# Will this change to a Trainium2 kernel pass its check?

The kernel runs 3 model parts in a row (gemma, jetmoe, whisper) on the 8 cores of one Trainium2 chip. It is written with Tile and Bass and kept as a source tree under src/, which a build step joins into one file. The check builds it, runs it in the instruction-level simulator with the race detector on, and compares the outputs with a reference. The source before the change passes.

## The change

~~~diff
--- a/src/common/arena.py
+++ b/src/common/arena.py
@@ -15,7 +15,6 @@
     def place(self, name, shape, dtype, at):
         size = product(shape[1:]) * BYTES[dtype]
         assert 0 <= at and at + size <= SBUF_BYTES and at % 32 == 0, (name, at, size)
-        print("PLACE", name, at, size)
         return self.sbuf.tile(list(shape), dtype, name=name, offset=at)
     def bank(self, name, shape, dtype, bank):
         size = product(shape[1:]) * BYTES[dtype]
--- /dev/null
+++ b/src/jetmoe/ahead.py
@@ -0,0 +1,88 @@
+from src.common.base import ALU, BF16, I32, N_CORES, P, ts
+from src.common.evacuate import copy
+from src.common.matmul import accumulate, turn
+from src.jetmoe.config import AHEAD, DSL, E, FIRST, GROUPS, NEXT_D, REST, UA
+def make_spread(k):
+    pool, at = k.nc.gpsimd, k.space.used["early"]
+    index = k.tile("early", "row_index", [E + 1, P], I32)
+    k.gate_of = k.tile("early", "gate_of", [P, P], at=at)
+    pool.iota(index[:].rearrange("p (e r) -> p e r", e=E), pattern=[[0, E], [1, P // E]], base=0, channel_multiplier=0)
+    k.spread = k.tile("early", "spread", [E + 1, P])
+    pool.tensor_scalar(k.spread[:], index[:], -1.0, None, ALU.mult)
+    block = k.spread[0:E, :]
+    pool.memset(block, 1.0)
+    pool.affine_select(
+        out=block, in_=block, pattern=[[1, P]], compare_op=ALU.is_ge, fill=0.0, base=0, channel_multiplier=-(P // E)
+    )
+    pool.affine_select(
+        out=block, in_=block, pattern=[[-1, P]], compare_op=ALU.is_ge, fill=0.0, base=P // E - 1,
+        channel_multiplier=P // E,
+    )
+def fill_table(k):
+    k.table = k.tile("late", "table", [E + 1, 2, P])
+    for n, (name, last) in enumerate((("slots", 1.0), ("gates", 0.0))):
+        k.nc.vector.memset(k.table[:, n, :], last)
+        k.nc.vector.tensor_copy(k.table[0:E, n, :], k.routing[name])
+def weigh_ahead(k):
+    ps = k.bank(4, [P, 2, P])
+    k.nc.tensor.matmul(
+        ps[:].rearrange("p a t -> p (a t)"), k.spread[:], k.table[:].rearrange("p a t -> p (a t)"), start=True, stop=True
+    )
+    copy(k.nc, "vector", k.gate_of[:], ps[:, 1, :])
+    for u in range(UA):
+        k.nc.vector.scalar_tensor_tensor(
+            k.weigh_ahead[:, u, :], ps[:, 0, :], 16.0 * u, k.gate_of[:], ALU.is_equal, ALU.mult
+        )
+def turn_rest(k, bank):
+    first, n = GROUPS[-1]
+    def products():
+        ps = k.bank(bank(), [AHEAD, n, P], BF16)
+        blocks = [k.ahead_cut[:, first + a, :] for a in range(n)]
+        k.last = turn(k.nc, [ps[:, a, :] for a in range(n)], blocks, k.const.ident)
+        return lambda: copy(k.nc, "scalar", k.ahead_send[1][:].rearrange("p (n c) -> p n c", c=P), ps[:])
+    return products
+def send_ahead(k, i, lane):
+    return k.ex.scatter(
+        k.ahead_recv[i][:], k.ahead_send[i][:], "R (u r) (S f) -> S (R r) u f", sizes=dict(u=UA), announce=False,
+        lane=lane,
+    )
+def split_columns(rank):
+    lo, hi, parts = rank * DSL, (rank + 1) * DSL, []
+    for owner in range(N_CORES):
+        for first, n, at in ((owner * FIRST, FIRST, 0), (NEXT_D + owner * REST, REST, FIRST)):
+            a, b = max(lo, first), min(hi, first + n)
+            if a < b:
+                parts.append((owner, slice(a - first + at, b - first + at), slice(a - lo, b - lo)))
+    return parts
+SPLIT_ENGINES = {
+    (0, 0): 4, (0, 1): 4, (1, 1): 2, (1, 2): 4, (1, 3): 2, (2, 3): 4, (2, 4): 4, (3, 4): 2, (3, 5): 4, (3, 6): 2,
+    (4, 6): 4, (4, 7): 4, (5, 0): 4, (5, 1): 2, (5, 2): 2, (6, 2): 2, (6, 3): 2, (6, 4): 2, (6, 5): 2, (7, 5): 2,
+    (7, 6): 2, (7, 7): 4,
+}
+def send_shared(k):
+    def moves(rank):
+        return [(to, [(k.s_ahead[:, there], k.s_send[:, 0, here])]) for to, there, here in split_columns(rank)]
+    return k.ex.route(moves, SPLIT_ENGINES, [k.s_ahead[:]], lane=False)
+def turned_pairs(k, m, tokens):
+    ident = k.const.ident[0:tokens, 0:tokens]
+    here = [(of[0:tokens, m:FIRST:2], ident) for of in (k.x_ahead, k.s_ahead)]
+    return here, [(k.ahead_recv[0][:, u, m::2], k.weigh_ahead[:, u, 0:tokens]) for u in range(UA)]
+def sum_ahead(k, bank):
+    def unit(i):
+        def products():
+            at, n = (0, FIRST) if i == 0 else (FIRST, REST)
+            ps = k.bank(bank(), [P, n])
+            pairs = [(k.const.ident[:], of[:, at : at + n]) for of in (k.x_ahead, k.s_ahead)]
+            pairs += [(k.weigh_ahead[:, u, :], k.ahead_recv[i][:, u, :]) for u in range(UA)]
+            k.last = accumulate(k.nc, ps[:], pairs)
+            return lambda: copy(k.nc, "scalar", k.ahead_out[:, at : at + n], ps[:])
+        return products
+    return [unit(i) for i in range(2)]
+def collect_ahead(k):
+    def pieces(rank):
+        return [
+            (k.y[:, 0, ts(rank, FIRST)], k.ahead_out[:, 0:FIRST]),
+            (k.y[:, 0, NEXT_D + rank * REST : NEXT_D + (rank + 1) * REST], k.ahead_out[:, FIRST:DSL]),
+        ]
+    k.ex_root.root(pieces, [k.y[:]], own=True, wait=False)
+
--- a/src/jetmoe/down.py
+++ b/src/jetmoe/down.py
@@ -42,7 +42,7 @@
         return
     nc, b = k.nc, CUT_BANKS[g][name]
     at, n = DOWN_BANKS[b]
-    getattr(nc, name).wait_ge(p.full[g], 1)
+    getattr(nc, name).wait_ge(p.full[g], 2)
     for c in range(N_CORES):
         src = bank_view(k.ps[b], n)[:, :, bass.ds(k.start_of[c], WIN)].rearrange("p a (u r) -> p a u r", u=2)
         dst = k.yw[:, at : at + n, :, c, :]
--- /dev/null
+++ b/src/whisper/fold.py
@@ -0,0 +1,42 @@
+from src.common.base import ALU, F32, ts
+from src.common.evacuate import copy, split_in_two
+from src.common.matmul import accumulate
+from src.common.norms import rsqrt_by_log, shared_moments, variance
+from src.whisper.config import CW, EPS, NK, T
+class Fold:
+    def __init__(self, k, name, tile, weights, bias):
+        self.k, self.name, self.tile, self.weights, self.bias = k, name, tile, weights, bias
+        self.width = CW * len(weights)
+    def products(self, i, gains, role):
+        if i == 0:
+            self.ps = self.k.bank(role, [2, self.width])
+        pairs = [(gains[:, a, :], self.weights[i][:, a, :]) for a in range(NK)]
+        pairs.append((self.k.second[:], self.bias[:, ts(i, CW)]))
+        self.k.last = accumulate(self.k.nc, self.ps[:, ts(i, CW)], pairs)
+    def split(self):
+        rows = self.tile(self.name + "_rows", [2, self.width], F32)
+        copy(self.k.nc, "vector", rows[:], self.ps[:])
+        self.terms = self.tile(self.name + "_terms", [2, 2, self.width])
+        split_in_two(self.k.nc, self.terms[:, 0, :], self.terms[:, 1, :], rows[:])
+    def spread(self, role):
+        k = self.k
+        self.gb = self.tile(self.name + "_gb", [T, 2, self.width], F32)
+        for n in range(2):
+            ps = k.bank(role, [T, self.width], turn=n)
+            accumulate(k.nc, ps[:], [(k.row_of[:, n, :], self.terms[:, part, :]) for part in range(2)])
+            copy(k.nc, "scalar", self.gb[:, n, :], ps[:])
+    def moments(self, shares):
+        st = self.tile(self.name + "_tot", [T, 4], F32)
+        self.nmean = shared_moments(self.k.nc, st, shares)
+        self.rstd = self.tile(self.name + "_rstd", [T, 1], F32)[:]
+        rsqrt_by_log(self.k.nc, self.rstd, variance(self.k.nc, st, EPS))
+    def apply(self, out, ps, first, n):
+        nc, cols = self.k.nc, slice(first * CW, (first + n) * CW)
+        tmp = self.tile(f"{self.name}_tmp{first}", [T, n * CW], F32)
+        nc.vector.scalar_tensor_tensor(
+            out=tmp[:], in0=self.gb[:, 0, cols], scalar=self.nmean, in1=ps, op0=ALU.mult, op1=ALU.add
+        )
+        nc.vector.scalar_tensor_tensor(
+            out=out, in0=tmp[:], scalar=self.rstd, in1=self.gb[:, 1, cols], op0=ALU.mult, op1=ALU.add
+        )
+
~~~

## Review

The diff raises the wait on p.full[g] in src/jetmoe/down.py from 1 to 2, and it adds two new files and drops one print. This look reads around that hunk: where is p.full created, who increments it and by how much, and what does the cut that waits on it read and write?

~~~text
$ cat -n src/jetmoe/down.py | sed -n '1,75p'
1	import concourse.bass as bass
2	from src.common.base import BF16, N_CORES, P, ts
3	from src.common.evacuate import copy
4	from src.common.matmul import multiply_used, turn
5	from src.common.plan import CUT_BANKS, DOWN_BANKS, TURN_BANKS
6	from src.jetmoe.config import (
7	    BATCHES, COMPLETE, DOWN, GROUPS, in_batch, N_GROUPS, N_PIECES, NF, PER_BANK, SEND_BEHIND, SPENT_FROM, WIN,
8	)
9	from src.jetmoe.plan import bank_view, block_place
10	def down_place(blk):
11	    return next((b, blk - first) for b, (first, n) in enumerate(DOWN_BANKS) if first <= blk < first + n)
12	def down_matmul(k, w, fb, blk):
13	    b, slot = down_place(blk)
14	    return multiply_used(
15	        k.nc, block_place(k.ps[b], slot), w, k.hid[:, fb, :], k.shape_reg, whole=fb == 0,
16	        start=fb == 0 and slot == 0, stop=fb == NF - 1,
17	    )
18	def down_order(n):
19	    _, rows, col, cols = DOWN[n]
20	    groups = [GROUPS[g] for g in range(N_GROUPS) if COMPLETE[g] == n]
21	    spans = [range(first - col, first - col + count) for first, count in groups] or [range(cols)]
22	    return [(a, c) for span in spans for a in range(rows) for c in span]
23	def down_pieces(k, p, pieces):
24	    seen = 0
25	    for n in pieces:
26	        row, _, col, cols = DOWN[n]
27	        piece = k.ring.take(k.nc.tensor, 2 * N_PIECES + n)
28	        order = down_order(n)
29	        ends = {sum(GROUPS[g]) - 1: p.full[g] for g in range(N_GROUPS) if COMPLETE[g] == n}
30	        for a, c in order:
31	            fb, blk = row + a, col + c
32	            need = max(down_place(blk)[0], fb // PER_BANK) + 1
33	            if n <= COMPLETE[0] and need > seen:
34	                k.nc.tensor.wait_ge(p.upped, need)
35	                seen = need
36	            mm = down_matmul(k, piece[:, ts(a * cols + c, P)], fb, blk)
37	            sems = [ends[blk]] if fb == NF - 1 and blk in ends else []
38	            done = [p.spent] if n >= SPENT_FROM else [p.spent, k.ring.freed]
39	            p.signal(mm, *(sems + done * ((a, c) == order[-1])))
40	def cut_windows(k, p, g, name):
41	    if name not in CUT_BANKS[g]:
42	        return
43	    nc, b = k.nc, CUT_BANKS[g][name]
44	    at, n = DOWN_BANKS[b]
45	    getattr(nc, name).wait_ge(p.full[g], 1)
46	    for c in range(N_CORES):
47	        src = bank_view(k.ps[b], n)[:, :, bass.ds(k.start_of[c], WIN)].rearrange("p a (u r) -> p a u r", u=2)
48	        dst = k.yw[:, at : at + n, :, c, :]
49	        last = copy(nc, name, dst, src)
50	    last.then_inc(p.cut[g], 1)
51	def turn_windows(k, p, g):
52	    nc = k.nc
53	    first, n = GROUPS[g]
54	    nc.tensor.wait_ge(p.cut[g], len(CUT_BANKS[g]))
55	    if g and TURN_BANKS[g] == TURN_BANKS[g - 1]:
56	        nc.tensor.wait_ge(p.rows[g - 1], 2)
57	    for u, b in enumerate(TURN_BANKS[g]):
58	        tb = k.ps[b][:].bitcast(BF16)
59	        blocks = [k.yw[:, first + a, u].rearrange("p s r -> p (s r)") for a in range(n)]
60	        turn(nc, [tb[:, ts(a, P)] for a in range(n)], blocks, k.const.ident, raises=(p, [p.turned[g]]))
61	def copy_rows(k, p, g, name):
62	    nc = k.nc
63	    _, n = GROUPS[g]
64	    u = 0 if name == "vector" else 1
65	    getattr(nc, name).wait_ge(p.turned[g], u + 1)
66	    i, at = in_batch(g)
67	    src, dst = k.ps[TURN_BANKS[g][u]][:].bitcast(BF16)[:, 0 : n * P], k.y_send[i][:, u, at : at + n * P]
68	    copy(nc, name, dst, src).then_inc(p.rows[g], 1)
69	def rows_done(k, p):
70	    done = {(p.rows[groups[-1]], 2): [k.y_send[i]] for i, groups in enumerate(BATCHES)}
71	    done[p.rows[N_GROUPS - 1], 2] += [k.yw, k.const.ident, k.hid, *k.ps]
72	    for n in range(SPENT_FROM, len(DOWN)):
73	        done[p.spent, n + 1] = k.ring.holding(2 * N_PIECES + n, 2 * N_PIECES + n)
74	    return done
75	def down_section(k, p):
~~~

Lines 29, 37 and 39 of src/jetmoe/down.py answer it: p.signal raises p.full[g] with the last matmul of each group, by an amount not shown; line 45 waits, then lines 47 to 49 copy PSUM to k.yw. From these names, this look finds every other use of full and the definitions of signal and multiply_used. By how much does p.signal raise, and who else touches full?

~~~text
$ grep -rnE '\bfull\b|def signal|def multiply_used|def raises|\.signal\(' src
src/jetmoe/down.py:29:        ends = {sum(GROUPS[g]) - 1: p.full[g] for g in range(N_GROUPS) if COMPLETE[g] == n}
src/jetmoe/down.py:39:            p.signal(mm, *(sems + done * ((a, c) == order[-1])))
src/jetmoe/down.py:45:    getattr(nc, name).wait_ge(p.full[g], 1)
src/jetmoe/plan.py:47:        for name in ("full", "cut", "turned"):
src/whisper/project.py:57:    full = k.tile("work", name + "f", [80, 2, T], F32)
src/whisper/project.py:59:        nc.vector.tensor_tensor(out=full[:, m, :], in0=yps[m][:], in1=final_res[:, m, :], op=ALU.add)
src/whisper/project.py:60:    return full
src/whisper/cross_query.py:9:    full = k.tile("work", "cqrows", [2, CW], F32)
src/whisper/cross_query.py:10:    k.last = multiply_out(k, "vector", full[:], "cq_rows", [*pairs, (k.second[:], k.b_cq[:])])
src/whisper/cross_query.py:12:    split_in_two(nc, k.cq_rows[:, 0, :], k.cq_rows[:, 1, :], full[:])
src/common/sections.py:16:    def signal(self, instruction, *sems):
src/common/stream.py:58:        self.signals.signal(instruction, *sems, *([] if self.left[piece] else [self.ring.freed]))
src/common/matmul.py:8:            raises[0].signal(last, *(raises[1] if n == len(pairs) - 1 else ()))
src/common/matmul.py:16:def multiply_used(nc, out, lhsT, rhs, register, whole, **how):
src/common/matmul.py:25:            raises[0].signal(last, *(raises[1] if n == len(outs) - 1 else ()))
src/build.py:3:The modules import each other as usual, by full path: "from src.common.arena import place", "from src.common import arena".
src/build.py:53:                sys.exit(f"{path_of(name)}:{n.lineno}: import src modules at the top of the file, by full path")
~~~

Line 16 of src/common/sections.py defines signal, line 47 of src/jetmoe/plan.py names full, and lines 29 and 45 of src/jetmoe/down.py are the uses of p.full in the list; the amount is still not shown. This look reads sections.py. How much does signal add per semaphore, and can one increment count differ between instructions?

~~~text
$ cat -n src/common/sections.py | sed -n '1,60p'
1	class Sections:
2	    def __init__(self, tc):
3	        self.tc, self.held = tc, {}
4	    def listed(self, kind, n):
5	        held = self.held.setdefault(kind, [])
6	        while len(held) < n:
7	            held.append(self.tc.alloc_semaphore(f"{kind}{len(held)}"))
8	        return held[:n]
9	    def counted(self, name, kind, n):
10	        return Section(self.tc, name, self.listed(kind, n))
11	    def timed(self, name, done):
12	        return self.tc.tile_critical(name=name, done={at: [tile[:] for tile in tiles] for at, tiles in done.items()})
13	class Signals:
14	    def __init__(self):
15	        self.owed = []
16	    def signal(self, instruction, *sems):
17	        queue = [*self.owed, *sems]
18	        if queue:
19	            instruction.then_inc(queue[0], 1)
20	        self.owed = queue[1:]
21	class Section:
22	    def __init__(self, tc, name, sems):
23	        self.tc, self.name, self.sems, self.done = tc, name, sems, {}
24	        self.count = [0] * len(sems)
25	    def __enter__(self):
26	        self.guard = self.tc.tile_critical(name=self.name, done=self.done)
27	        self.marker = self.guard.__enter__()
28	        return self
29	    def __exit__(self, *error):
30	        return self.guard.__exit__(*error)
31	    def mark(self, instruction, n, tiles=(), by=1):
32	        instruction.then_inc(self.sems[n], by)
33	        self.count[n] += by
34	        at = self.sems[n], self.count[n]
35	        self.done.setdefault(at, []).extend(tile[:] for tile in tiles)
36	        return at
37	    def wait(self, engine, *marks):
38	        for sem, value in marks:
39	            engine.wait_ge(sem, value)
~~~

Lines 16 to 20 of src/common/sections.py show signal adding 1 per listed semaphore, one semaphore per instruction, the rest owed to later ones; so one listing gives one increment. Line 8 hands out the same held semaphores per kind. Line 47 of src/jetmoe/plan.py, from the earlier list, names full: is each full[g] its own semaphore, and could another section raise or clear it?

~~~text
$ cat -n src/jetmoe/plan.py | sed -n '1,75p'
1	from functools import partial
2	from src.common.base import F32, N_CORES, P
3	from src.common.sections import Signals
4	from src.common.stream import Ring
5	from src.jetmoe.config import (
6	    batch_width, BATCHES, CAP, D, DSL, E, FSJ, FSL, N_BANKS, N_GROUPS, ND, NEXT_D, NF, OWN, PIECE, RING, STRIDE, T,
7	    TB,
8	)
9	MINE1 = 16384
10	KEEP_JUNK = 16384
11	def place_tiles(k):
12	    lay, batches = partial(k.space.lay, k), range(len(BATCHES))
13	    lay("xT", xT=[P, ND, T])
14	    lay("ws", ws=[P, 2, ND, FSL])
15	    k.free("xT", "ws")
16	    lay("x", F32, sg=[P, NF, CAP])
17	    k.free("x")
18	    lay("x", y=[P, TB, D])
19	    lay("xT", hid=[P, NF, CAP], yw=[P, ND, 2, N_CORES, 16])
20	    k.y_send = [k.tile("ws", f"y_send{i}", [P, 2, batch_width(i)]) for i in batches]
21	    lay("rows", hT=[P, ND, CAP], hsT=[P, 2, T], hs_last=[P, FSL])
22	    lay("keep", sx=[P, D])
23	    lay("keep", F32, sg_s=[P, FSL], sg_last=[P, FSL])
24	    lay("keep", hs=(2, [P, FSL]), s_send=[P, TB, DSL], wsd=[P, FSJ, DSL])
25	    k.junk = k.tile("keep", "junk", [P, D], at=KEEP_JUNK)
26	    lay("early", gates=[P, TB, E])
27	    k.ring = Ring(k.tc, [k.tile("ring", f"ring{i}", [P, PIECE]) for i in range(RING)])
28	    lay("hs_all", hs_all=[P, FSJ, T])
29	    lay("next", x_next=[P, NEXT_D])
30	    k.y_recv = [k.tile("recv", f"y_recv{i}", [P, 2, batch_width(i)]) for i in batches]
31	    k.mine = [
32	        k.tile(region, f"mine{i}", [OWN, batch_width(i)], at=at)
33	        for i, (region, at) in enumerate((("mine0", 0), ("x", MINE1), ("mine2", 0)))
34	    ]
35	    k.ps = [k.bank(i, [P, 512]) for i in range(N_BANKS)]
36	    k.pipe, k.sums = Pipeline(k), {}
37	def block_place(bank, slot):
38	    return bank[:, slot * STRIDE : slot * STRIDE + CAP]
39	def bank_view(bank, n, at=0, width=CAP):
40	    return bank[:, 0 : n * STRIDE].rearrange("p (a s) -> p a s", s=STRIDE)[:, :, at : at + width]
41	class Pipeline(Signals):
42	    def __init__(self, k):
43	        super().__init__()
44	        alloc = k.tc.alloc_semaphore
45	        for name in ("blocks", "gated", "upped", "filled", "taken"):
46	            setattr(self, name, alloc(name))
47	        for name in ("full", "cut", "turned"):
48	            setattr(self, name, [alloc(f"{name}{g}") for g in range(N_GROUPS)])
49	        steps = k.sections.listed("step", 5 + N_GROUPS)
50	        self.started, self.tile3, self.summed, self.sent, self.spent, *self.rows = steps
~~~

Line 29 of src/jetmoe/down.py keys ends by COMPLETE and GROUPS, and lines 12 to 39 use DOWN, NF and down_pieces, whose values and callers those lines did not show. This look follows those names. How many pieces satisfy COMPLETE[g] == n for one g, and how often is each piece issued?

~~~text
$ grep -rnE '\b(COMPLETE|GROUPS|N_GROUPS|DOWN|NF|SPENT_FROM|down_pieces|cut_windows|Plan|UP_GROUPS)\b' src/jetmoe
src/jetmoe/down.py:7:    BATCHES, COMPLETE, DOWN, GROUPS, in_batch, N_GROUPS, N_PIECES, NF, PER_BANK, SEND_BEHIND, SPENT_FROM, WIN,
src/jetmoe/down.py:16:        start=fb == 0 and slot == 0, stop=fb == NF - 1,
src/jetmoe/down.py:19:    _, rows, col, cols = DOWN[n]
src/jetmoe/down.py:20:    groups = [GROUPS[g] for g in range(N_GROUPS) if COMPLETE[g] == n]
src/jetmoe/down.py:23:def down_pieces(k, p, pieces):
src/jetmoe/down.py:26:        row, _, col, cols = DOWN[n]
src/jetmoe/down.py:29:        ends = {sum(GROUPS[g]) - 1: p.full[g] for g in range(N_GROUPS) if COMPLETE[g] == n}
src/jetmoe/down.py:33:            if n <= COMPLETE[0] and need > seen:
src/jetmoe/down.py:37:            sems = [ends[blk]] if fb == NF - 1 and blk in ends else []
src/jetmoe/down.py:38:            done = [p.spent] if n >= SPENT_FROM else [p.spent, k.ring.freed]
src/jetmoe/down.py:40:def cut_windows(k, p, g, name):
src/jetmoe/down.py:53:    first, n = GROUPS[g]
src/jetmoe/down.py:63:    _, n = GROUPS[g]
src/jetmoe/down.py:71:    done[p.rows[N_GROUPS - 1], 2] += [k.yw, k.const.ident, k.hid, *k.ps]
src/jetmoe/down.py:72:    for n in range(SPENT_FROM, len(DOWN)):
src/jetmoe/down.py:79:            down_pieces(k, p, range(done, COMPLETE[g] + 3))
src/jetmoe/down.py:81:            done = COMPLETE[g] + 3
src/jetmoe/down.py:82:        down_pieces(k, p, range(done, len(DOWN)))
src/jetmoe/down.py:87:                cut_windows(k, p, g, name)
src/jetmoe/down.py:90:                cut_windows(k, p, g, name)
src/jetmoe/config.py:9:NF = F // P
src/jetmoe/config.py:27:GROUPS = ((0, 6), (6, 6), (12, 2), (14, 2))
src/jetmoe/config.py:28:N_GROUPS = len(GROUPS)
src/jetmoe/config.py:30:DOWN = (
src/jetmoe/config.py:36:SPENT_FROM = len(DOWN) - RING
src/jetmoe/config.py:37:RING_PARTS = (0, 2, 6, RING, 2 * N_PIECES + len(DOWN))
src/jetmoe/config.py:39:COMPLETE = (9, 11, 14, 14)
src/jetmoe/config.py:40:SEND_BEHIND = COMPLETE[1]
src/jetmoe/config.py:44:    first, (last, n) = GROUPS[BATCHES[i][0]][0], GROUPS[BATCHES[i][-1]]
src/jetmoe/config.py:50:    return i, GROUPS[g][0] * P - batch_columns(i).start
src/jetmoe/fallback.py:11:from src.jetmoe.config import batch_columns, CAP, D, E, EPS, N_BANKS, ND, NF, OWN, T, TB, WIN
src/jetmoe/fallback.py:36:        self.w = tile("w", "w", [P, NF * 512])
src/jetmoe/fallback.py:40:        self.hid = tile("hid", "hid", [P, NF, P])
src/jetmoe/fallback.py:68:    with k.tc.For_i(0, NF // n, 1) as f:
src/jetmoe/fallback.py:86:        w = s.w[:].rearrange("p (f d) -> p f d", f=NF)
src/jetmoe/fallback.py:89:        accumulate(nc, ps, [(s.hid[:, f, :], w[:, f, :]) for f in range(NF)])
src/jetmoe/plan.py:6:    batch_width, BATCHES, CAP, D, DSL, E, FSJ, FSL, N_BANKS, N_GROUPS, ND, NEXT_D, NF, OWN, PIECE, RING, STRIDE, T,
src/jetmoe/plan.py:16:    lay("x", F32, sg=[P, NF, CAP])
src/jetmoe/plan.py:19:    lay("xT", hid=[P, NF, CAP], yw=[P, ND, 2, N_CORES, 16])
src/jetmoe/plan.py:48:            setattr(self, name, [alloc(f"{name}{g}") for g in range(N_GROUPS)])
(60 lines in all)
~~~

Line 48 of plan.py allocates one semaphore per group, named with its number; config.py lines 27 and 39 show four groups and COMPLETE 9, 11, 14, 14; down_pieces is called at down.py lines 79 and 82. This look reads from line 75: are the ranges passed there disjoint, and which engines issue down_pieces, cut_windows and turn_windows, in what order?

~~~text
$ cat -n src/jetmoe/down.py | sed -n '75,110p'
75	def down_section(k, p):
76	    with k.sections.timed("down", rows_done(k, p)):
77	        done = 0
78	        for g in range(2):
79	            down_pieces(k, p, range(done, COMPLETE[g] + 3))
80	            turn_windows(k, p, g)
81	            done = COMPLETE[g] + 3
82	        down_pieces(k, p, range(done, len(DOWN)))
83	        for g in (2, 3):
84	            turn_windows(k, p, g)
85	        for name in ("vector", "scalar"):
86	            for g in (0, 1):
87	                cut_windows(k, p, g, name)
88	                copy_rows(k, p, g, name)
89	            for g in (2, 3):
90	                cut_windows(k, p, g, name)
91	            for g in (2, 3):
92	                copy_rows(k, p, g, name)
93	        k.nc.gpsimd.wait_ge(p.spent, SEND_BEHIND)
~~~

Lines 7, 19, 26 and 37 of down.py depend on DOWN, NF, GROUPS and COMPLETE, and the list pointed to config.py lines 9, 27, 30 and 39, but the DOWN rows were cut off. This look reads the table. Which pieces reach the last fb, and do their columns hold the last block of each group exactly once?

~~~text
$ cat -n src/jetmoe/config.py | sed -n '1,56p'
1	from src.common.base import cut, EIGHT, N_CORES, P
2	T = 512
3	TB = T // P
4	D = 2048
5	NEXT_D = 1280
6	ND = D // P
7	E = 8
8	F = 2816
9	NF = F // P
10	FS = 1408
11	FSL = FS // N_CORES
12	FSA, FSB = P, FSL - P
13	OWN = T // N_CORES
14	EPS = 1e-5
15	CAP = 168
16	WIN = 32
17	STRIDE = 170
18	PER_BANK = 3
19	N_BANKS = 8
20	UNIT = 2048
21	PIECE = 2 * UNIT
22	N_PIECES = ND * F // PIECE
23	BLOCKS_PER_PIECE = PIECE // P
24	RING = 11
25	UP_START = 10
26	BLOCKS_BEFORE = 11
27	GROUPS = ((0, 6), (6, 6), (12, 2), (14, 2))
28	N_GROUPS = len(GROUPS)
29	BATCHES = ((0,), (1,), (2, 3))
30	DOWN = (
31	    [(r, 2, 0, 16) for r in range(0, 16, 2)]
32	    + [(16, 3, 0, 6), (19, 3, 0, 6)]
33	    + [(16, 3, 6, 6), (19, 3, 6, 6)]
34	    + [(16, 3, 12, 4), (19, 2, 12, 4), (21, 1, 12, 4)]
35	)
36	SPENT_FROM = len(DOWN) - RING
37	RING_PARTS = (0, 2, 6, RING, 2 * N_PIECES + len(DOWN))
38	BESIDE = dict(dmas=4, flight=6)
39	COMPLETE = (9, 11, 14, 14)
40	SEND_BEHIND = COMPLETE[1]
41	FSJ = FSL // 16
42	DSL = D // N_CORES
43	def batch_columns(i):
44	    first, (last, n) = GROUPS[BATCHES[i][0]][0], GROUPS[BATCHES[i][-1]]
45	    return slice(first * P, (last + n) * P)
46	def batch_width(i):
47	    return batch_columns(i).stop - batch_columns(i).start
48	def in_batch(g):
49	    i = next(i for i, groups in enumerate(BATCHES) if g in groups)
50	    return i, GROUPS[g][0] * P - batch_columns(i).start
51	def input_shard_spec():
52	    return {
53	        **cut("w_gate w_up w_down", EIGHT, None, None),
54	        **cut("w_sg w_su w_sd", None, EIGHT),
55	    }
~~~

The list of signal calls pointed to src/common/matmul.py lines 8, 16 and 25; down.py line 36 takes mm from down_matmul, which returns the result of multiply_used at line 14, and line 39 signals on it, while the number of instructions behind mm is not shown. This look reads the function. Does mm stand for one instruction, and can its increment run twice or go to another semaphore?

~~~text
$ cat -n src/common/matmul.py | sed -n '1,40p'
1	from src.common.base import BF16, P
2	from src.common.evacuate import copy
3	def accumulate(nc, out, pairs, start=True, stop=True, raises=None, **how):
4	    pairs = list(pairs)
5	    for n, (lhsT, rhs) in enumerate(pairs):
6	        last = nc.tensor.matmul(out, lhsT, rhs, start=start and n == 0, stop=stop and n == len(pairs) - 1, **how)
7	        if raises is not None:
8	            raises[0].signal(last, *(raises[1] if n == len(pairs) - 1 else ()))
9	    return last
10	def accumulate_in_parts(nc, out, pairs, cuts):
11	    pairs, last = list(pairs), None
12	    for n, (lhsT, rhs) in enumerate(pairs):
13	        if n in cuts:
14	            yield last
15	        last = nc.tensor.matmul(out, lhsT, rhs, start=n == 0, stop=n == len(pairs) - 1)
16	def multiply_used(nc, out, lhsT, rhs, register, whole, **how):
17	    if not whole:
18	        out, rhs = out.shape_from_register(register), rhs.shape_from_register(register)
19	    return nc.tensor.matmul(out, lhsT, rhs, skip_group_check=True, **how)
20	def turn(nc, outs, blocks, ident, raises=None):
21	    for n, (out, block) in enumerate(zip(outs, blocks)):
22	        rows = block.shape[0]
23	        last = nc.tensor.transpose(out, block, ident[0:rows, 0:rows])
24	        if raises is not None:
25	            raises[0].signal(last, *(raises[1] if n == len(outs) - 1 else ()))
26	    return last
27	def multiply_out(k, engine, out, role, pairs, turns=0):
28	    ps = k.bank(role, list(out.shape), turn=turns)
29	    last = accumulate(k.nc, ps[:], pairs)
30	    copy(k.nc, engine, out, ps[:])
31	    return last
32	def turn_out(k, engine, out, role, blocks, turns=0):
33	    ps = k.bank(role, list(out.shape), BF16, turn=turns)
34	    turn(k.nc, [ps[:, n, :] for n in range(len(blocks))], blocks, k.const.ident)
35	    copy(k.nc, engine, out, ps[:])
36	def spread_row(nc, out, row, const):
37	    return nc.tensor.matmul(out, const.ones[0:1, 0 : out.shape[0]], row, start=True, stop=True)
38	def make_zeros(k, region, columns=512):
39	    k.zeros = k.tile(region, "zeros", [P, columns])
40	    k.nc.vector.memset(k.zeros[:], 0.0)
~~~

Lines 30 to 39 of config.py put fb 21 with blocks 5, 11, 13 and 15 once each in pieces 9, 11, 14 and 14; down.py lines 79 and 82 use disjoint ranges; matmul.py line 19 returns one matmul. So each full[g] gets one increment per pass. Following down_section and Pipeline: how often do they run, under which branch or loop, and are the diff's new modules imported?

~~~text
$ grep -rnE 'down_section|Pipeline\(|place_tiles|sem_clear|clear_sem|\.pipe\b|tc\.If|For_i|jetmoe\.ahead|whisper\.fold|import fallback|run_fallback|jetmoe\.fallback' src
src/jetmoe/down.py:75:def down_section(k, p):
src/jetmoe/fallback.py:68:    with k.tc.For_i(0, NF // n, 1) as f:
src/jetmoe/fallback.py:83:    with k.tc.For_i(0, D // n, 1) as c:
src/jetmoe/fallback.py:98:    with tc.For_i(0, TB, 1) as b:
src/jetmoe/order.py:14:from src.jetmoe.down import down_section
src/jetmoe/order.py:15:from src.jetmoe.fallback import overflow_counts, overflow_flag, overflow_limits, recompute_dense
src/jetmoe/order.py:21:from src.jetmoe.plan import place_tiles
src/jetmoe/order.py:29:    place_tiles(k)
src/jetmoe/order.py:95:    p = k.pipe
src/jetmoe/order.py:104:    down_section(k, p)
src/jetmoe/order.py:123:    with k.tc.If(flag > 0, preferred_fallthrough_block=True, label="overflow"):
src/jetmoe/plan.py:11:def place_tiles(k):
src/jetmoe/plan.py:36:    k.pipe, k.sums = Pipeline(k), {}
src/jetmoe/plan.py:41:class Pipeline(Signals):
src/schedule.py:53:    jetmoe.fallback(j)
src/gemma/order.py:17:from src.gemma.plan import place_tiles, XS_AT
src/gemma/order.py:26:    place_tiles(k)
src/gemma/plan.py:5:def place_tiles(k):
~~~

The earlier list showed src/build.py with a rule about import paths at lines 3 and 53, while the diff adds src/jetmoe/ahead.py and src/whisper/fold.py; the lines so far did not show how files are selected. This look reads build.py. Does the joined file take modules reached by imports from src/main.py, or any file in the tree?

~~~text
$ cat -n src/build.py | sed -n '1,80p'
1	"""Joins the modules under src/ into the graded kernel file: python src/build.py [output file].
2	
3	The modules import each other as usual, by full path: "from src.common.arena import place", "from src.common import arena".
4	The walk starts at src/main.py. In the joined file each module's top-level names get the module's path as a prefix, so two
5	modules may use the same name. Not supported: "import *", imports of src modules inside a function, look-ups of a
6	module's names by string (globals(), getattr on a module), assignments to another module's names.
7	"""
8	import ast
9	import json
10	import sys
11	from pathlib import Path
12	
13	SRC = Path(__file__).resolve().parent
14	NAME = (SRC / "NAME").read_text().strip()
15	FUNCS = (ast.FunctionDef, ast.AsyncFunctionDef, ast.Lambda)
16	COMPS = (ast.ListComp, ast.SetComp, ast.DictComp, ast.GeneratorExp)
17	
18	
19	def path_of(module):
20	    return SRC.parent / (module.replace(".", "/") + ".py")
21	
22	
23	def bound(nodes):
24	    """Names that these statements bind in their own scope."""
25	    out, todo = set(), list(nodes)
26	    while todo:
27	        n = todo.pop()
28	        if isinstance(n, (ast.FunctionDef, ast.AsyncFunctionDef, ast.ClassDef)):
29	            out.add(n.name)
30	        elif isinstance(n, (ast.Import, ast.ImportFrom)):
31	            out |= {(a.asname or a.name).split(".")[0] for a in n.names}
32	        elif isinstance(n, COMPS):
33	            todo += [x for x in ast.walk(n) if isinstance(x, ast.NamedExpr)]
34	        elif not isinstance(n, ast.Lambda):
35	            if isinstance(n, ast.Name) and not isinstance(n.ctx, ast.Load):
36	                out.add(n.id)
37	            if isinstance(n, (ast.ExceptHandler, ast.MatchAs, ast.MatchStar)) and n.name:
38	                out.add(n.name)
39	            todo += ast.iter_child_nodes(n)
40	    return out
41	
42	
43	class Module:
44	    def __init__(self, name):
45	        self.name, self.text = name, path_of(name).read_text()
46	        self.tree = ast.parse(self.text, str(path_of(name)))
47	        self.prefix = "" if name == "src.main" else name.removeprefix("src.").replace(".", "_") + "__"
48	        self.names, self.modules, self.drop, self.edits, self.strong, self.futures = {}, {}, [], [], set(), []
49	        for n in ast.walk(self.tree):
50	            ours = isinstance(n, ast.ImportFrom) and (n.level or (n.module or "").split(".")[0] == "src")
51	            ours = ours or isinstance(n, ast.Import) and any(a.name.split(".")[0] == "src" for a in n.names)
52	            if ours and (n not in self.tree.body or getattr(n, "level", 0)):
53	                sys.exit(f"{path_of(name)}:{n.lineno}: import src modules at the top of the file, by full path")
54	            if ours:
55	                self.drop.append(n)
56	                for a in n.names:
57	                    if isinstance(n, ast.Import):
58	                        if not a.asname:
59	                            sys.exit(f"{path_of(name)}:{n.lineno}: write 'import {a.name} as x'")
60	                        self.modules[a.asname] = a.name
61	                    elif path_of(f"{n.module}.{a.name}").exists():
62	                        self.modules[a.asname or a.name] = f"{n.module}.{a.name}"
63	                    else:
64	                        self.names[a.asname or a.name] = (n.module, a.name, n.lineno)
65	            elif isinstance(n, ast.ImportFrom) and n.module == "__future__":
66	                self.drop.append(n)
67	        self.own = bound(n for n in self.tree.body if n not in self.drop)
68	        self.imports = list(dict.fromkeys([m for m, _, _ in self.names.values()] + list(self.modules.values())))
69	
70	    def resolve(self, name, at):
71	        if name in self.own:
72	            return self.name, self.prefix + name
73	        if name not in self.names:
74	            sys.exit(f"{at}: {self.name} has no name {name}")
75	        module, there, line = self.names[name]
76	        return load(module).resolve(there, f"{path_of(self.name)}:{line}")
77	
78	    def edit(self, line, col, old, new):
79	        if new != old:
80	            self.edits.append((line, col, old, new))
~~~

The list puts down_section at order.py line 104, Pipeline at plan.py line 36 and overflow under tc.If at order.py line 123; it has no import by path of jetmoe.ahead or whisper.fold, and build.py lines 4, 57 to 64 and 76 load modules through imports. This look reads order.py. Is line 104 in a loop or branch, and does other code raise full before the cuts?

~~~text
$ cat -n src/jetmoe/order.py | sed -n '84,130p'
84	    hs.append(shared_activate(k, 1))
85	    evacuate_gathered(k, (ND - 1,))
86	    shared_products(k, 2)
87	    shared_turn(k, 0, hs[0])
88	    evacuate_gathered(k, range(0, 4))
89	    shared_turn(k, 1, hs[1])
90	    hs.append(shared_activate(k, 2))
91	    evacuate_gathered(k, range(4, BLOCKS_BEFORE))
92	    shared_products(k, 3)
93	    shared_turn(k, 2, hs[2])
94	def routed(k):
95	    p = k.pipe
96	    keep_own_rows(k)
97	    gate_section(k, p)
98	    sent = shared_gather_send(k)
99	    load_window_starts(k)
100	    up_start_section(k, p)
101	    for arrival in sent:
102	        k.ex.announce(arrival)
103	    up_section(k, p)
104	    down_section(k, p)
105	def combine(k):
106	    shared = shared_rows_exchange(k)
107	    rows = [send_rows(k, i) for i in range(len(BATCHES))]
108	    k.rows_sent = k.ex.last_send
109	    k.tc.mark_branch_hint_location("overflow", "LikelyTaken")
110	    yield
111	    k.ex.announce(shared)
112	    for i, groups in enumerate(BATCHES):
113	        for g in groups:
114	            start_sums(k, g)
115	        k.ex.announce(rows[i])
116	        for g in groups:
117	            finish_sums(k, g)
118	            copy_sums(k, g)
119	        hand_on(k, i)
120	    k.ex.settle()
121	def fallback(k):
122	    flag = k.nc.values_load(k.flag[:], min_val=0, max_val=N_CORES * E + E)
123	    with k.tc.If(flag > 0, preferred_fallthrough_block=True, label="overflow"):
124	        recompute_dense(k)
125	def open_root(k):
126	    k.ex_root = Exchange(k.net, [k.y[:]], sends=len(BATCHES) * TB, lanes=len(BATCHES), stream="root")
127	def collections(k):
128	    return [lambda i=i, b=b: collect(k, i, b) for b in range(TB) for i in range(len(BATCHES))]
129	def collected(k):
130	    k.ex_root.root_arrived([k.y[:]])
~~~

The build.py lines show at 61 and 62 that a module can also be imported by bare name from its package, a form the last list would miss. CUT_BANKS at down.py lines 41 and 54 also decides which engine waits on full and what stands behind it. Is ahead or fold imported in any form, and what do CUT_BANKS and TURN_BANKS hold?

~~~text
$ grep -rnE 'import .*\b(ahead|fold)\b|\.(ahead|fold) import|CUT_BANKS|TURN_BANKS|DOWN_BANKS|PLACE|jetmoe\.order|\.sems\b|\.owed\b' src
src/jetmoe/down.py:5:from src.common.plan import CUT_BANKS, DOWN_BANKS, TURN_BANKS
src/jetmoe/down.py:11:    return next((b, blk - first) for b, (first, n) in enumerate(DOWN_BANKS) if first <= blk < first + n)
src/jetmoe/down.py:41:    if name not in CUT_BANKS[g]:
src/jetmoe/down.py:43:    nc, b = k.nc, CUT_BANKS[g][name]
src/jetmoe/down.py:44:    at, n = DOWN_BANKS[b]
src/jetmoe/down.py:54:    nc.tensor.wait_ge(p.cut[g], len(CUT_BANKS[g]))
src/jetmoe/down.py:55:    if g and TURN_BANKS[g] == TURN_BANKS[g - 1]:
src/jetmoe/down.py:57:    for u, b in enumerate(TURN_BANKS[g]):
src/jetmoe/down.py:67:    src, dst = k.ps[TURN_BANKS[g][u]][:].bitcast(BF16)[:, 0 : n * P], k.y_send[i][:, u, at : at + n * P]
src/common/arena.py:18:        print("PLACE", name, at, size)
src/common/sections.py:15:        self.owed = []
src/common/sections.py:17:        queue = [*self.owed, *sems]
src/common/sections.py:20:        self.owed = queue[1:]
src/common/sections.py:23:        self.tc, self.name, self.sems, self.done = tc, name, sems, {}
src/common/sections.py:32:        instruction.then_inc(self.sems[n], by)
src/common/sections.py:34:        at = self.sems[n], self.count[n]
src/common/plan.py:51:DOWN_BANKS = ((0, 3), (3, 3), (6, 3), (9, 3), (12, 2), (14, 2))
src/common/plan.py:52:CUT_BANKS = ({"vector": 0, "scalar": 1}, {"vector": 2, "scalar": 3}, {"vector": 4}, {"scalar": 5})
src/common/plan.py:53:TURN_BANKS = ((6, 7), (6, 7), (0, 1), (4, 5))
src/common/exchange.py:19:        slots = list(self.cc.sems)[-(sends + lanes) :]
~~~

No import of ahead or fold appeared in any form, and src/common/plan.py line 52 puts the first wait on both vector and scalar with group 0. Order.py line 104 stands in no loop or branch of routed; who calls routed was not read. Each full[g] gets one increment per pass against a wait for two. Does the run stop as the count implies?

## Verdict

1. The change raises the wait at src/jetmoe/down.py:45 on p.full[g] from 1 to 2, drops the print at src/common/arena.py:18 and adds two modules.
2. New memory or engine orders: the grep over src/ found no import of ahead or fold; src/build.py:57-64 collects modules from imports, so neither should enter the joined file. The print changes no placement.
3. Before, down.py:29, 37 and 39 raised full[g] at the matmul of fb 21 on the last block of group g, and sections.py:16-20 adds 1 per listing. The wait for 1 matched it.
4. Other increments: plan.py:48 allocates each full[g] by its own name. In the grep, p.full appears at down.py:29 and 45. By config.py:30-39, blocks 5, 11, 13 and 15 meet fb 21 once each, in pieces 9, 11, 14 and 14; the ranges at down.py:79-82 are disjoint; matmul.py:19 returns one matmul. The count reaches 1, not 2.
5. Blocking: CUT_BANKS (common/plan.py:52) makes vector and scalar both wait on full[0]. Without their cuts p.cut[0] stays below 2, so the tensor engine waits at down.py:54 before the later pieces at line 79. Nothing behind can add to full[0].
6. Open: the caller of routed was not read; a second pass could not help, since the first already stops. A nonzero initial semaphore value was not ruled out, but is unlikely.
7. The risk that weighs most fires: a wait that is never met.

Forecast: deadlock.

## The check

~~~text
tile_stack_gemma_jetmoe_whisper.py: 50 modules, 3109 lines
E   concourse.bass_interp.DeadlockException: Deadlock detected!
Core 3 deadlocked waiting for Sem196 (full0), sem=1 is_ge 2 in I-6274
Core 3 deadlocked waiting for Sem196 (full0), sem=1 is_ge 2 in I-6239
Core 3 deadlocked waiting for Sem213 (step8), sem=0 is_ge 2 in I-25124
Core 3 deadlocked waiting for Sem210 (step5), sem=0 is_ge 2 in I-6386
Core 3 deadlocked waiting for Sem200 (cut0), sem=0 is_ge 2 in I-6176
(cores stuck: [0, 1, 2, 3, 4, 5, 6, 7]; every core's waits and its program are in check.log)
1 failed
~~~

## Finding the cause

The run answered that the count does stop the kernel: full0 stands at 1 against a wait for 2 in I-6274 and I-6239, and cut0 stays at 0 against 2 in I-6176, with all eight cores stuck. This patch puts line 45 of src/jetmoe/down.py back to the one increment that line 37 provides. Does the run then pass?

The message names full0 at 1 against a wait for 2, twice on core 3, and cut0 at 0 against a wait for 2. The change raised the wait at src/jetmoe/down.py:45 from 1 to 2. Line 37 lists full[g] for one matmul, that of fb 21 on the last block of group g, and src/common/sections.py:19 adds 1 for it, so full0 stops at 1. CUT_BANKS in src/common/plan.py:52 gives group 0 a vector and a scalar cut, and both stop at line 45. Neither reaches line 50, so cut0 stays at 0 and the tensor engine stops at line 54. step5 and step8 are from the list that plan.py:49 names; line 50 unpacks them as started onward, so step8 is likely a rows count that line 68 never raised.

~~~diff
--- a/src/jetmoe/down.py
+++ b/src/jetmoe/down.py
@@ -42,7 +42,7 @@
         return
     nc, b = k.nc, CUT_BANKS[g][name]
     at, n = DOWN_BANKS[b]
-    getattr(nc, name).wait_ge(p.full[g], 2)
+    getattr(nc, name).wait_ge(p.full[g], 1)
     for c in range(N_CORES):
         src = bank_view(k.ps[b], n)[:, :, bass.ds(k.start_of[c], WIN)].rearrange("p a (u r) -> p a u r", u=2)
         dst = k.yw[:, at : at + n, :, c, :]
~~~

The kernel likely passes. With the wait at 1, the single increment of full[g] should release both cuts, cut0 should reach 2, and the tensor engine should go on. The removed print and the two modules without an importer likely leave the instructions as they were before the change.

~~~text
tile_stack_gemma_jetmoe_whisper.py: 50 modules, 3109 lines
Relative error of output 0 in the simulator: 7.891e-03
Relative error of output 1 in the simulator: 8.938e-03
Relative error of output 2 in the simulator: 1.003e-02
1 passed
~~~

## Why

In src/jetmoe/down.py, line 37 lists p.full[g] for a single matmul per group, the one with fb 21 on the group's last block, and signal in src/common/sections.py adds 1 for it. The change made line 45 wait for 2. The failing run shows the shortfall on core 3: full0 at 1 against 2 in two instructions, and cut0 at 0 against 2. Vector and scalar both wait there for group 0, so neither reached the increment of cut0 at line 50, for which the tensor engine waits at line 54. Putting back the 1 at line 45, with the rest of the change left in place, let the check pass, which isolates that line. In these runs, waiting on each full[g] for its one increment held, and waiting for two deadlocked at full0.

Read before the verdict: src/jetmoe/down.py:1-75, src/common/sections.py:1-60, src/jetmoe/plan.py:1-75, src/jetmoe/down.py:75-110, src/jetmoe/config.py:1-56, src/common/matmul.py:1-40, src/build.py:1-80, src/jetmoe/order.py:84-130.
